# Will this change to a Trainium2 kernel pass its check?

The kernel runs 4 model parts in a row (aimv2, gmlpb, mamba370, rnnt) on the 8 cores of one Trainium2 chip. It is written with Tile and Bass and kept as a source tree under src/, which a build step joins into one file. The check builds it, runs it in the instruction-level simulator with the race detector on, and compares the outputs with a reference. The source before the change passes.

## The change

~~~diff
--- a/src/common/consts.py
+++ b/src/common/consts.py
@@ -12,6 +12,7 @@
     "scrap": (CONST + 5184, [128, 1], F32),
     "causalf": (CONST + 5504, [128, 128], F32),
     "onef": (CONST + 6016, [128, 1], F32),
+    "heads": (CONST + 6048, [12, 4], BF16),
 }
 def _fill(k, name, value):
     k.nc.gpsimd.memset(k[name][:], value)
@@ -33,6 +34,10 @@
     return _diagonals(k, "ident", 1.0)
 def rest(k):
     _fill(k, "onef", 1.0)
+    t, g = k["heads"][:], k.nc.gpsimd
+    k.pool.hold(g, k.pool(g.memset(t, 0.0)))
+    for shift in (0, -4, -8):
+        k.pool.hold(g, k.pool(g.affine_select(out=t, in_=t, compare_op=ALU.not_equal, fill=1.0, base=shift, pattern=[[-1, 4]], channel_multiplier=1)))
     _diagonals(k, "identf", 1.0)
     _diagonals(k, "fold", 1.0, 64)
     _diagonals(k, "fold4", 0.25, 32)
--- a/src/gmlpb/dense_out.py
+++ b/src/gmlpb/dense_out.py
@@ -27,7 +27,7 @@
         finished(k, "y1", (dve, c))
         warm(k, k.bank[4], 8)
         finished(k, "send4", (dve, norm_in(k, c, k.bank[6])))
+        tap_diagonals(k)
         for _ in down_first(k, 1, k.bank[4], 22):
             pass
-        tap_diagonals(k)
 
--- a/src/mamba370/mix.py
+++ b/src/mamba370/mix.py
@@ -9,7 +9,7 @@
         k, nc = self.k, self.k.nc
         bank = self.ring.take(nc.tensor)
         k.act.hold(nc.tensor, self.rows)
-        c = k.pe(nc.tensor.matmul(bank[:], k["identf"][0:4, h:h + 1].to_broadcast([4, 128]), k["run"][:], start=True, stop=True))
+        c = k.pe(nc.tensor.matmul(bank[:], k["heads"][:, h:h + 1].to_broadcast([12, 128]), k["run3"][:], start=True, stop=True))
         self.scaled[h] = (bank, c)
     def fade(self, h):
         k, nc, rc, i = self.k, self.k.nc, self.k["runc"], h % 2
--- a/src/mamba370/plan.py
+++ b/src/mamba370/plan.py
@@ -14,7 +14,8 @@
     "u": (W + 28672, [128, 4, T], BF16),
     "zs": (W + 9728, [128, 2, T], BF16),
     **{n: (EXTRA + 64 * i, [128, 4, 4], F32) for i, n in enumerate(("xb", "ab", "da", "runp"))},
-    "run": (W + 47872, [4, T], F32),
+    "parts": (EXTRA + 256, [128, 4, 12], BF16),
+    "run3": (W + 47872, [12, T], BF16),
     "th0": (W + 49920, [128, T], BF16),
     "th1": (W + 50944, [128, T], BF16),
     "runc": (W + 51968, [128, 4, 4], F32),
--- a/src/mamba370/sequence.py
+++ b/src/mamba370/sequence.py
@@ -32,6 +32,7 @@
         p.conv(1)
         k.dve.hold(nc.tensor, mix.columns)
         p.gate(0, k.bank[7])
+        mix.spread(2)
         mix.fade(1)
         mix.join(0)
         k.dve.hold(nc.tensor, got)
@@ -39,11 +40,10 @@
         vd = link.values(k, p.u[1], k.bank[1])
         mix.acc = k.bank[3:5]
         mix.product(0, vd)
-        mix.spread(2)
         mix.fade(2)
+        mix.spread(3)
         mix.join(1)
         mix.product(1, vd)
-        mix.spread(3)
         mix.fade(3)
         p.gate(1, k.bank[2])
         k.stream.release("wf", k.pe, k.pe.n)
--- a/src/mamba370/steps.py
+++ b/src/mamba370/steps.py
@@ -1,4 +1,4 @@
-from src.common.dims import ACT, ALU
+from src.common.dims import ACT, ALU, BF16
 from src.mamba370.config import DT, T
 def wide(t):
     return t.unsqueeze(1).to_broadcast([128, 4, 4])
@@ -24,17 +24,25 @@
     return dve(nc.vector.scalar_tensor_tensor(da[:], dt[:], -1.0, wide(k["hf"][:]), ALU.mult, ALU.mult))
 def running_sum(k, ready, bank, row_bank):
     nc, pe, act, dve = k.nc, k.pe, k.act, k.dve
-    da, runp = k["da"][:].rearrange("p r h -> p (r h)"), k["runp"]
+    da, runp, parts = k["da"][:].rearrange("p r h -> p (r h)"), k["runp"], k["parts"]
     dve.hold(nc.tensor, ready)
     nc.tensor.matmul(bank[:, 16:32], k["causalf"][:], da, start=True, stop=False, skip_group_check=True)
     for r in (3, 2, 1):
         last = nc.tensor.matmul(bank[:, 32 - 4 * r:32], k["onef"][:].to_broadcast([128, 128]), da[:, 0:4 * r], start=False, stop=r == 1, skip_group_check=True)
     pe.hold(nc.vector, pe(last))
-    c = dve(nc.vector.tensor_copy(runp[:], bank[:, 16:32].rearrange("p (r h) -> p r h", r=4)))
+    total = bank[:, 16:32].rearrange("p (r h) -> p r h", r=4)
+    dve(nc.vector.tensor_copy(parts[:, :, 0:4], total))
+    dve.hold(nc.vector)
+    dve(nc.vector.tensor_tensor(runp[:], total, parts[:, :, 0:4], ALU.subtract))
+    dve.hold(nc.vector)
+    dve(nc.vector.tensor_copy(parts[:, :, 4:8], runp[:]))
+    dve.hold(nc.vector)
+    c = dve(nc.vector.tensor_tensor(parts[:, :, 8:12], runp[:], parts[:, :, 4:8], ALU.subtract))
     dve.hold(nc.tensor, c)
+    rows = row_bank[:].bitcast(BF16)
     for r in range(4):
-        last = nc.tensor.transpose(row_bank[0:4, 128 * r:128 * r + 128], runp[:, r, :], k["identf"][:])
+        last = nc.tensor.transpose(rows[0:12, 128 * r:128 * r + 128], parts[:, r, :], k["ident"][:])
     pe.hold(nc.scalar, pe(last))
-    rows = act(nc.scalar.copy(k["run"][:], row_bank[0:4, 0:T]))
-    return rows, dve(nc.vector.tensor_scalar(k["runc"][:], bank[:, 16:32].rearrange("p (r h) -> p r h", r=4), -1.0, None, ALU.mult))
+    copied = act(nc.scalar.copy(k["run3"][:], rows[0:12, 0:T]))
+    return copied, dve(nc.vector.tensor_scalar(k["runc"][:], total, -1.0, None, ALU.mult))
 
--- a/src/schedule.py
+++ b/src/schedule.py
@@ -35,10 +35,9 @@
     exchange.send(k, (k["recv3"][:], k["send3"][:], "R f S q t -> S f R q t"))
     dense_out(k)
     exchange.send(k, (k["recv4"][:], k["send4"][:], "R p q l -> S p R q l"))
-    y1, = outputs.gather(k, ("y1_all", k["y1"][:]))
     sequence(k)
     exchange.send(k, (k["recv5"][:], k["send5"][:], "R p S f l -> S p R f l"))
-    first, rest = outputs.gather(k, ("y0_first", k["y0_0"][:]), ("y0_rest", k["y0_1"][:]))
+    y1, first, rest = outputs.gather(k, ("y1_all", k["y1"][:]), ("y0_first", k["y0_0"][:]), ("y0_rest", k["y0_1"][:]))
     last(k)
     outputs.store(k, outs[1], y1, ABC)
     y2, = outputs.gather(k, ("y2_all", k["y2"][:]))
~~~

## Review

The change adds tiles heads, parts and run3, and src/common/consts.py holds the constants. Which bytes do the constants occupy, and does 6048 in CONST lie clear of the neighbours of heads?

~~~text
$ cat -n src/common/consts.py | sed -n '1,43p'
1	from src.common.arena import CONST
2	from src.common.dims import ALU, BF16, F32, SEQ, STEPS
3	PLAN = {
4	    "ident": (CONST, [128, 128], BF16),
5	    "ones": (CONST + 256, [128, 128], BF16),
6	    "causal": (CONST + 512, [128, 128], BF16),
7	    "identf": (CONST + 768, [128, 128], F32),
8	    "sel": (CONST + 1280, [128, STEPS, 32], BF16),
9	    "eps": (CONST + 2944, [128, 1], F32),
10	    "fold": (CONST + 2976, [128, 128], F32),
11	    "fold4": (CONST + 4672, [128, 128], F32),
12	    "scrap": (CONST + 5184, [128, 1], F32),
13	    "causalf": (CONST + 5504, [128, 128], F32),
14	    "onef": (CONST + 6016, [128, 1], F32),
15	}
16	def _fill(k, name, value):
17	    k.nc.gpsimd.memset(k[name][:], value)
18	def _diagonals(k, name, fill, step=128):
19	    t, g = k[name][:], k.nc.gpsimd
20	    c = k.pool(g.memset(t, 0.0))
21	    k.pool.hold(g, c)
22	    for shift in range(step - 128, 128, step):
23	        c = k.pool(g.affine_select(out=t, in_=t, compare_op=ALU.not_equal, fill=fill, base=shift, pattern=[[-1, 128]], channel_multiplier=1))
24	        k.pool.hold(g, c)
25	    return c
26	def _causal(k, name):
27	    t, g = k[name][:], k.nc.gpsimd
28	    k.pool.hold(g, k.pool(g.memset(t, 1.0)))
29	    k.pool(g.affine_select(out=t, in_=t, compare_op=ALU.is_ge, fill=0.0, base=0, pattern=[[1, 128]], channel_multiplier=-1))
30	def first(k):
31	    _fill(k, "eps", 1e-5)
32	    _fill(k, "ones", 1.0)
33	    return _diagonals(k, "ident", 1.0)
34	def rest(k):
35	    _fill(k, "onef", 1.0)
36	    _diagonals(k, "identf", 1.0)
37	    _diagonals(k, "fold", 1.0, 64)
38	    _diagonals(k, "fold4", 0.25, 32)
39	    _causal(k, "causal")
40	    _causal(k, "causalf")
41	    t, g = k["sel"], k.nc.gpsimd
42	    k.pool.hold(g, k.pool(g.memset(t[:], 0.0)))
43	    k.pool(g.affine_select(out=t[:, :, 0:SEQ], in_=t[:, :, 0:SEQ], compare_op=ALU.not_equal, fill=1.0, base=0, pattern=[[-SEQ, STEPS], [-1, SEQ]], channel_multiplier=1))
~~~

The diff showed src/mamba370/plan.py with the tiles that the change replaces. Which offsets do run and runp have, and do parts and run3 overlap a neighbour in that plan?

~~~text
$ cat -n src/mamba370/plan.py | sed -n '1,38p'
1	from src.common.arena import EXTRA, RECV
2	from src.common.arena import WORK as W
3	from src.common.dims import AB, BF16, CORES, F32
4	from src.mamba370.config import DIM, T
5	PLAN = {
6	    "dtap": (W + 41728, [128, 16, 128], BF16),
7	    "hn": (W + 16896, [AB, 512], BF16),
8	    "mjunk": (W + 17920, [AB, 512], BF16),
9	    "send4": (W + 18944, [128, 4, AB], BF16),
10	    "mstats": (W + 64896, [128, 8], F32),
11	    "recv4": (RECV + 8704, [128, CORES, 4, AB], BF16),
12	    "mhT": (W + 20448, [128, 4, T], BF16),
13	    "pre": (W + 24544, [128, 4, 516], BF16),
14	    "u": (W + 28672, [128, 4, T], BF16),
15	    "zs": (W + 9728, [128, 2, T], BF16),
16	    **{n: (EXTRA + 64 * i, [128, 4, 4], F32) for i, n in enumerate(("xb", "ab", "da", "runp"))},
17	    "run": (W + 47872, [4, T], F32),
18	    "th0": (W + 49920, [128, T], BF16),
19	    "th1": (W + 50944, [128, T], BF16),
20	    "runc": (W + 51968, [128, 4, 4], F32),
21	    "dtc": (W + 52032, [128, 4, 4], F32),
22	    "vd": (W + 52096, [128, 4, 4, 64], BF16),
23	    "gtd": (W + 54144, [128, 4, 128], BF16),
24	    "gto": (W + 55168, [128, 768], BF16),
25	    "fdd0": (W + 56704, [128, 4, 128], BF16),
26	    "fdo0": (W + 57728, [128, 768], BF16),
27	    "fdo1": (W + 16896, [128, 768], BF16),
28	    "fdd1": (W + 18432, [128, 4, 128], BF16),
29	    "dg": (W + 59264, [128, 4, 128], F32),
30	    **{f"ltd{i}": (W + 61312 + 1024 * i, [128, 4, 128], BF16) for i in range(2)},
31	    **{f"lto{i}": (W + (63360 if i == 0 else 8192), [128, 768], BF16) for i in range(2)},
32	    "mix": (W + 6144, [128, T], F32),
33	    "send5": (EXTRA + 6144, [128, CORES, 2, AB], BF16),
34	    "recv5": (RECV + 12800, [128, CORES, 2, AB], BF16),
35	    "mg": (W + 24576, [128, 16, AB], BF16),
36	    "sq": (W + 26624, [128, 16, AB], BF16),
37	    "y2": (W + 22528, [AB, DIM], BF16),
38	}
~~~

The listings and the diff together show onef at CONST + 6016, then heads at CONST + 6048, and runp at EXTRA + 192 before parts at EXTRA + 256; T is not printed. Where do CONST, EXTRA and the regions behind them begin?

~~~text
$ cat -n src/common/arena.py | sed -n '1,19p'
1	from concourse import mybir
2	from src.common.dims import BF16, F32
3	KB = 1024
4	TOTAL = 206 * KB
5	CONST = 0
6	RECV = 6 * KB
7	WORK = 22 * KB
8	RING = 86 * KB
9	SLOT = 8 * KB
10	SLOTS = 14
11	EXTRA = RING + SLOT * SLOTS
12	class Arena:
13	    def __init__(self, nc):
14	        self.nc = nc
15	        self.slab = nc.alloc_sbuf_tensor("arena", [128, TOTAL], mybir.dt.uint8)
16	        self.base = 16512
17	        self.bank = [nc.alloc_psum_tensor(f"bank{b}", [128, 512], F32) for b in range(8)]
18	    def place(self, name, offset, shape, dtype=BF16):
19	        return self.nc.alloc_sbuf_tensor_at(name, list(shape), dtype, offset=self.base + offset)
~~~

The plan lines left open who else lies near parts. Which tiles in the whole of src are placed with CONST or EXTRA?

~~~text
$ grep -rnE 'EXTRA|CONST\b' src
src/aimv2/plan.py:2:from src.common.arena import CONST, EXTRA, RECV
src/aimv2/plan.py:24:    "send1b": (EXTRA + 6144, [128, 8, D], BF16),
src/aimv2/plan.py:25:    "mx": (CONST + 5216, [128, 10, 4], F32),
src/aimv2/plan.py:26:    "nm": (CONST + 5376, [128, 10], F32),
src/aimv2/plan.py:27:    "rinv": (CONST + 5440, [128, 12], F32),
src/common/arena.py:5:CONST = 0
src/common/arena.py:11:EXTRA = RING + SLOT * SLOTS
src/common/consts.py:1:from src.common.arena import CONST
src/common/consts.py:4:    "ident": (CONST, [128, 128], BF16),
src/common/consts.py:5:    "ones": (CONST + 256, [128, 128], BF16),
src/common/consts.py:6:    "causal": (CONST + 512, [128, 128], BF16),
src/common/consts.py:7:    "identf": (CONST + 768, [128, 128], F32),
src/common/consts.py:8:    "sel": (CONST + 1280, [128, STEPS, 32], BF16),
src/common/consts.py:9:    "eps": (CONST + 2944, [128, 1], F32),
src/common/consts.py:10:    "fold": (CONST + 2976, [128, 128], F32),
src/common/consts.py:11:    "fold4": (CONST + 4672, [128, 128], F32),
src/common/consts.py:12:    "scrap": (CONST + 5184, [128, 1], F32),
src/common/consts.py:13:    "causalf": (CONST + 5504, [128, 128], F32),
src/common/consts.py:14:    "onef": (CONST + 6016, [128, 1], F32),
src/common/vectors.py:2:from src.common.arena import CONST
src/common/vectors.py:8:    "rows": (CONST + 3488, [ROWS, 128], BF16),
src/common/vectors.py:9:    "cols": (CONST + 3744, [128, ROWS], F32),
src/common/vectors.py:10:    "urows": (CONST + 4032, [16, 96], BF16),
src/common/vectors.py:11:    "ucols": (CONST + 4224, [96, 16], F32),
src/common/vectors.py:12:    "skip": (CONST + 4288, [128, 2], BF16),
src/common/vectors.py:13:    "hdt": (CONST + 4320, [128, 2, 4], BF16),
src/common/vectors.py:14:    "hf": (CONST + 4352, [128, 4], F32),
src/common/vectors.py:15:    "h0": (CONST + 4384, [128, 128], BF16),
src/common/vectors.py:16:    "ghalf": (CONST + 4640, [128, 4], F32),
src/gmlpb/plan.py:1:from src.common.arena import EXTRA, RECV
src/gmlpb/plan.py:5:WPP = [W + 12352, W + 13888, W + 16640, W + 18176, *(EXTRA + 1536 * i for i in range(4))]
src/mamba370/plan.py:1:from src.common.arena import EXTRA, RECV
src/mamba370/plan.py:16:    **{n: (EXTRA + 64 * i, [128, 4, 4], F32) for i, n in enumerate(("xb", "ab", "da", "runp"))},
src/mamba370/plan.py:33:    "send5": (EXTRA + 6144, [128, CORES, 2, AB], BF16),
~~~

The plan lines gave offsets but not the order of use. In which order does the mamba370 section run project, running_sum, spread and product, and what holds stand between them?

~~~text
$ cat -n src/mamba370/sequence.py | sed -n '1,60p'
1	from src.aimv2.down import down_rest
2	from src.common.feed import Feed, warm
3	from src.common.section import behind, finished, section
4	from src.mamba370 import link
5	from src.mamba370.mix import Mix
6	from src.mamba370.project import Project, in_order
7	from src.mamba370.steps import running_sum, softplus, step_sizes
8	EXP = "exp_and_others"
9	def sequence(k):
10	    nc = k.nc
11	    with section(k, "mamba_sequence"):
12	        p = Project(k, k.bank[1:3], k.bank[3:5])
13	        for lane, c in in_order(k):
14	            lane.hold(nc.tensor, c)
15	        ready = step_sizes(k, k.bank[7])
16	        k.pe.hold(nc.sync)
17	        k.stream.issue("mwo10")
18	        nc.scalar.preload_act_table_set(EXP)
19	        p.tile(2, nc.vector, k.dve)
20	        ready = softplus(k, ready)
21	        p.tile(3, nc.scalar, k.act)
22	        p.tile(0, nc.vector, k.dve)
23	        mix = Mix(k, k.bank[5:7], running_sum(k, ready, k.bank[7], k.bank[0]))
24	        p.conv(2)
25	        p.tile(1, nc.scalar, k.act)
26	        mix.spread(0)
27	        p.conv(3)
28	        mix.fade(0)
29	        mix.spread(1)
30	        p.conv(0)
31	        got, copied = link.links(k, [(k.dve, p.u[3]), (k.act, mix.rows), *p.evac.values()], [k.bank[1], k.bank[2], k.bank[0]])
32	        p.conv(1)
33	        k.dve.hold(nc.tensor, mix.columns)
34	        p.gate(0, k.bank[7])
35	        mix.fade(1)
36	        mix.join(0)
37	        k.dve.hold(nc.tensor, got)
38	        k.act.hold(nc.tensor, copied)
39	        vd = link.values(k, p.u[1], k.bank[1])
40	        mix.acc = k.bank[3:5]
41	        mix.product(0, vd)
42	        mix.spread(2)
43	        mix.fade(2)
44	        mix.join(1)
45	        mix.product(1, vd)
46	        mix.spread(3)
47	        mix.fade(3)
48	        p.gate(1, k.bank[2])
49	        k.stream.release("wf", k.pe, k.pe.n)
50	        mix.join(2)
51	        first = mix.finish(0, nc.gpsimd, k.pool)
52	        mix.product(2, vd)
53	        warm(k, k.bank[0], 4)
54	        mix.join(3)
55	        mix.product(3, vd)
56	        end = mix.finish(1, nc.vector, k.dve)
57	        finished(k, "send5", (k.dve, end), (k.pool, first))
58	        behind(k)
59	        k.stream.issue("mwo11")
60	        Feed(down_rest(k, k.bank[0])).drain()
~~~

How does mix.py take a bank for spread, and which engine read frees that bank again?

~~~text
$ cat -n src/mamba370/mix.py | sed -n '1,59p'
1	from src.common.dims import A, AB, ACT, ALU, CORES, STEPS
2	from src.common.lanes import Ring
3	from src.mamba370.config import BEHIND, HEAD
4	class Mix:
5	    def __init__(self, k, banks, sums):
6	        self.k, self.ring, (self.rows, self.columns) = k, Ring(banks), sums
7	        self.scaled, self.read, self.exp, self.joined = {}, {}, {}, {}
8	    def spread(self, h):
9	        k, nc = self.k, self.k.nc
10	        bank = self.ring.take(nc.tensor)
11	        k.act.hold(nc.tensor, self.rows)
12	        c = k.pe(nc.tensor.matmul(bank[:], k["identf"][0:4, h:h + 1].to_broadcast([4, 128]), k["run"][:], start=True, stop=True))
13	        self.scaled[h] = (bank, c)
14	    def fade(self, h):
15	        k, nc, rc, i = self.k, self.k.nc, self.k["runc"], h % 2
16	        bank, c = self.scaled[h]
17	        k.pe.hold(nc.vector, c)
18	        k.dve.hold(nc.vector, self.columns)
19	        k.dve.hold(nc.scalar, self.columns)
20	        if h:
21	            k.act.hold(nc.vector, self.exp[h - 1][0])
22	        for a in range(4):
23	            last = nc.vector.tensor_scalar(k["dg"][:, a, :], bank[:, 128 * a:128 * a + 128], rc[:, a, h:h + 1], 0.0, ALU.add, ALU.min)
24	        n = k.dve(last)
25	        k.pe.hold(nc.scalar, c)
26	        k.dve.hold(nc.scalar, max(n, self.joined.get(h - 2, 0)))
27	        diag = k.act(nc.scalar.activation(k[f"fdd{i}"][:], k["dg"][:], ACT.Exp))
28	        for a, (lo, cols) in enumerate(BEHIND):
29	            last = nc.scalar.activation(k[f"fdo{i}"][:, lo:lo + cols], bank[:, 128 * a + 128:512], ACT.Exp, bias=rc[:, a, h:h + 1])
30	        self.exp[h] = (diag, k.act(last))
31	        self.ring.give((k.act, self.exp[h][1]))
32	    def join(self, h):
33	        k, nc, i = self.k, self.k.nc, h % 2
34	        k.act.hold(nc.vector, self.exp[h][1])
35	        if h > 1:
36	            k.pe.hold(nc.vector, self.read[h - 2])
37	        k.dve(nc.vector.tensor_tensor(k[f"ltd{i}"][:], k[f"fdd{i}"][:], k["gtd"][:], ALU.mult))
38	        self.joined[h] = k.dve(nc.vector.tensor_tensor(k[f"lto{i}"][:], k[f"fdo{i}"][:], k["gto"][:], ALU.mult))
39	    def product(self, h, ready):
40	        k, nc, i = self.k, self.k.nc, h % 2
41	        out = self.acc[h // 2][HEAD * i:HEAD * i + HEAD, :]
42	        k.dve.hold(nc.tensor, max(self.joined[h], ready))
43	        for a in range(4):
44	            last = nc.tensor.matmul(out[:, 128 * a:128 * a + 128], k["vd"][:, a, h, :], k[f"ltd{i}"][:, a, :], start=a == 0, stop=False, skip_group_check=True)
45	            if a < 3:
46	                lo, cols = BEHIND[a]
47	                last = nc.tensor.matmul(out[:, 128 * a + 128:512], k["vd"][:, a, h, :], k[f"lto{i}"][:, lo:lo + cols], start=False, stop=a == 2, skip_group_check=True)
48	        self.read[h] = k.pe(last)
49	    def finish(self, f, engine, lane):
50	        k, nc, mix, send, zs = self.k, self.k.nc, self.k["mix"], self.k["send5"], self.k["zs"]
51	        k.pe.hold(nc.vector, self.read[2 * f + 1])
52	        if f:
53	            k.pool.hold(nc.vector)
54	        c = k.dve(nc.vector.scalar_tensor_tensor(mix[:], k["u"][:, f, :], k["skip"][:, f:f + 1], self.acc[f][:], ALU.mult, ALU.add))
55	        k.dve.hold(engine, c)
56	        view = lambda t: t.rearrange("p (i c j) -> p c i j", i=STEPS, c=CORES)
57	        lane(engine.tensor_tensor(send[:, :, f, 0:A].rearrange("p c (i j) -> p c i j", i=STEPS), view(mix[:, 0:480]), view(zs[:, f, 0:480]), ALU.mult))
58	        view = lambda t: t.rearrange("p (c j) -> p c j", c=CORES)
59	        return lane(engine.tensor_tensor(send[:, :, f, A:AB], view(mix[:, 480:512]), view(zs[:, f, 480:512]), ALU.mult))
~~~

The diff showed the counters as k.pe, k.dve, k.act and k.pool with hold calls. What do a call and a hold of such a lane do, with and without a count?

~~~text
$ cat -n src/common/lanes.py | sed -n '1,31p'
1	class Lane:
2	    def __init__(self, tc, name):
3	        self.sem, self.n, self.seen = tc.alloc_semaphore(name), 0, {}
4	    def restart(self):
5	        self.n, self.seen = 0, {}
6	    def __call__(self, inst, by=1):
7	        inst.then_inc(self.sem, by)
8	        self.n += by
9	        return self.n
10	    def dma(self, inst):
11	        return self(inst, 16)
12	    def hold(self, engine, count=None):
13	        count = self.n if count is None else count
14	        if count > self.seen.get(engine.engine, 0):
15	            engine.wait_ge(self.sem, count)
16	            self.seen[engine.engine] = count
17	class Ring:
18	    def __init__(self, items):
19	        self.items, self.turn = list(items), -1
20	        self.credit = [None] * len(self.items)
21	    def restart(self):
22	        self.credit = [None] * len(self.items)
23	    def take(self, *engines):
24	        self.turn += 1
25	        credit = self.credit[self.turn % len(self.items)]
26	        for lane, count in credit or ():
27	            for engine in engines:
28	                lane.hold(engine, count)
29	        return self.items[self.turn % len(self.items)]
30	    def give(self, *credit, back=0):
31	        self.credit[(self.turn - back) % len(self.items)] = credit
~~~

Ring.give credits the slot of the latest take (lanes.py 30 and 31), and the new order takes for spread(2) before fade(1) gives: spread(3) then likely finds no credit for bank 6. The arena lines place RECV at 6144 and EXTRA at 202752, so heads at bytes 6048 to 6055 ends ahead of RECV; the grep showed gmlpb WPP and send1b in EXTRA. Where does y1 lie among the gmlpb tiles?

~~~text
$ cat -n src/gmlpb/plan.py | sed -n '1,23p'
1	from src.common.arena import EXTRA, RECV
2	from src.common.arena import WORK as W
3	from src.common.dims import ABC, BF16, CORES, F32
4	from src.gmlpb.config import DIM, HALF, T
5	WPP = [W + 12352, W + 13888, W + 16640, W + 18176, *(EXTRA + 1536 * i for i in range(4))]
6	PLAN = {
7	    **{f"wpp{i}": (WPP[i], [ABC, CORES, ABC], BF16) for i in range(8)},
8	    "y1": (W + 15552, [ABC, DIM], BF16),
9	    "wposT": (W + 20480, [ABC, CORES, T], BF16),
10	    "gs": (W + 41728, [ABC, HALF], BF16),
11	    "bs": (W + 44800, [ABC, HALF], BF16),
12	    "brow": (W + 47872, [128, HALF], BF16),
13	    "gxn": (W + 50976, [ABC, DIM], BF16),
14	    "ghT": (W + 52000, [128, 4, ABC], BF16),
15	    "gstats": (W + 52768, [ABC, 32], F32),
16	    "gv": (W + 52896, [ABC, HALF], F32),
17	    "send3": (W + 52896, [ABC, CORES, 2, ABC], BF16),
18	    "prod": (W + 55968, [ABC, 16, ABC], BF16),
19	    "gvn": (W + 59040, [ABC, HALF], BF16),
20	    "uT": (W + 62112, [ABC, 16, ABC], BF16),
21	    "recv2": (RECV + 2560, [ABC, CORES, 192], BF16),
22	    "recv3": (RECV + 5632, [ABC, CORES, 2, ABC], BF16),
23	}
~~~

The sequence lines showed section, finished and behind around the mamba370 work. How does a section order its tile accesses against other sections?

~~~text
$ cat -n src/common/section.py | sed -n '1,27p'
1	from contextlib import contextmanager
2	@contextmanager
3	def section(k, name):
4	    for lane in k.lanes:
5	        lane.restart()
6	    k.stream.restart()
7	    k.used, k.early, done = {}, {}, {}
8	    with k.tc.tile_critical(name=name, done=done):
9	        yield
10	        ends = [(lane, lane.n) for lane in k.lanes if lane.n and lane not in k.loose]
11	        for tensor_name, tensor in k.used.items():
12	            for lane, count in k.early.get(tensor_name, ends):
13	                done.setdefault((lane.sem, count), []).append(tensor[:])
14	        for lane in k.lanes:
15	            if lane.n:
16	                done.setdefault((lane.sem, lane.n), [])
17	    k.used = None
18	def finished(k, names, *at):
19	    for n in [names] if isinstance(names, str) else names:
20	        k.early[n] = at
21	def behind(k):
22	    t = k["scrap"]
23	    k.dve(k.nc.vector.memset(t[0:1, 0:1], 0.0))
24	    k.act(k.nc.scalar.copy(t[32:33, 0:1], k["eps"][32:33, :]))
25	    if k.pool.n:
26	        k.pool.hold(k.nc.gpsimd)
27	        k.pool(k.nc.gpsimd.memset(t[64:65, 0:1], 0.0))
~~~

The diff showed the changed chain of parts and run3 in steps.py. In the old file, which holds stand before the reads of bank 7 and of row_bank, and what is the sequence in softplus?

~~~text
$ cat -n src/mamba370/steps.py | sed -n '1,39p'
1	from src.common.dims import ACT, ALU
2	from src.mamba370.config import DT, T
3	def wide(t):
4	    return t.unsqueeze(1).to_broadcast([128, 4, 4])
5	def step_sizes(k, bank):
6	    nc, pe, act, dve = k.nc, k.pe, k.act, k.dve
7	    xb, ab = k["xb"], k["ab"]
8	    for r in range(4):
9	        for kt in range(4):
10	            last = nc.tensor.matmul(bank[:, 4 * r:4 * r + 4], k["mhT"][:, kt, 128 * r:128 * r + 128], k["wf"][:, kt, DT:DT + 4], start=kt == 0, stop=kt == 3)
11	    pe.hold(nc.vector, pe(last))
12	    c = dve(nc.vector.tensor_tensor(xb[:], bank[:, 0:16].rearrange("p (r h) -> p r h", r=4), wide(k["hdt"][:, 0, :]), ALU.add))
13	    dve.hold(nc.scalar, c)
14	    for func, extra in ((ACT.Abs, {}), (ACT.Exp, {"scale": -1.0}), (ACT.Ln, {"bias": 1.0})):
15	        act.hold(nc.scalar)
16	        c = act(nc.scalar.activation(ab[:], (xb if func is ACT.Abs else ab)[:], func, **extra))
17	    return c
18	def softplus(k, ready):
19	    nc, dve = k.nc, k.dve
20	    xb, ab, da, dt = k["xb"], k["ab"], k["da"], k["dtc"]
21	    k.act.hold(nc.vector, ready)
22	    dve(nc.vector.scalar_tensor_tensor(dt[:], xb[:], 0.0, ab[:], ALU.max, ALU.add))
23	    dve.hold(nc.vector)
24	    return dve(nc.vector.scalar_tensor_tensor(da[:], dt[:], -1.0, wide(k["hf"][:]), ALU.mult, ALU.mult))
25	def running_sum(k, ready, bank, row_bank):
26	    nc, pe, act, dve = k.nc, k.pe, k.act, k.dve
27	    da, runp = k["da"][:].rearrange("p r h -> p (r h)"), k["runp"]
28	    dve.hold(nc.tensor, ready)
29	    nc.tensor.matmul(bank[:, 16:32], k["causalf"][:], da, start=True, stop=False, skip_group_check=True)
30	    for r in (3, 2, 1):
31	        last = nc.tensor.matmul(bank[:, 32 - 4 * r:32], k["onef"][:].to_broadcast([128, 128]), da[:, 0:4 * r], start=False, stop=r == 1, skip_group_check=True)
32	    pe.hold(nc.vector, pe(last))
33	    c = dve(nc.vector.tensor_copy(runp[:], bank[:, 16:32].rearrange("p (r h) -> p r h", r=4)))
34	    dve.hold(nc.tensor, c)
35	    for r in range(4):
36	        last = nc.tensor.transpose(row_bank[0:4, 128 * r:128 * r + 128], runp[:, r, :], k["identf"][:])
37	    pe.hold(nc.scalar, pe(last))
38	    rows = act(nc.scalar.copy(k["run"][:], row_bank[0:4, 0:T]))
39	    return rows, dve(nc.vector.tensor_scalar(k["runc"][:], bank[:, 16:32].rearrange("p (r h) -> p r h", r=4), -1.0, None, ALU.mult))
~~~

The sequence lines showed link.links with banks 1, 2 and 0 and link.values with bank 1. Which tiles does link read and write, and which waits order bank 0 after the copy of the rows?

~~~text
$ cat -n src/mamba370/link.py | sed -n '1,33p'
1	from src.common.dims import ALU, BF16
2	from src.mamba370.config import BEHIND, T
3	def values(k, ready, bank):
4	    nc, pe, dve = k.nc, k.pe, k.dve
5	    dve.hold(nc.tensor, ready)
6	    ps = bank[:].bitcast(BF16)
7	    for r in range(4):
8	        for f in range(2):
9	            last = nc.tensor.transpose(ps[:, 256 * r + 128 * f:256 * r + 128 * f + 128], k["u"][:, f, 128 * r:128 * r + 128], k["ident"][:])
10	    pe.hold(nc.vector, pe(last))
11	    dve.hold(nc.vector)
12	    dt = k["dtc"][:].rearrange("p r h -> p (r h)").unsqueeze(2).to_broadcast([128, 16, 64])
13	    return dve(nc.vector.tensor_tensor(k["vd"][:].rearrange("p r h e -> p (r h) e"), ps.rearrange("p (g e) -> p g e", e=64), dt, ALU.mult))
14	def links(k, ready, banks):
15	    nc, pe, dve, act = k.nc, k.pe, k.dve, k.act
16	    for lane, c in ready:
17	        lane.hold(nc.tensor, c)
18	    places = ((banks[0], 0), (banks[1], 0), (banks[2], 0), (banks[1], 384))
19	    counts = {}
20	    for a in (0, 2, 1, 3):
21	        bank, at = places[a]
22	        t0 = 128 * a
23	        counts[a] = pe(nc.tensor.matmul(bank[:, at:at + T - t0], k["u"][:, 2, t0:t0 + 128], k["u"][:, 3, t0:T], start=True, stop=True))
24	    for a in (0, 2, 1, 3):
25	        bank, at = places[a]
26	        pe.hold(nc.vector, counts[3] if a == 1 else counts[a])
27	        last = dve(nc.vector.tensor_tensor(k["gtd"][:, a, :], bank[:, at:at + 128], k["causal"][:], ALU.mult))
28	    dve.hold(nc.scalar, last)
29	    for a in range(3):
30	        bank, at = places[a]
31	        lo, n = BEHIND[a]
32	        copied = act(nc.scalar.copy(k["gto"][:, lo:lo + n], bank[:, at + 128:at + 128 + n]))
33	    return last, copied
~~~

The diff moved tap_diagonals ahead of down_first in dense_out. What does dense_out run before it, and what could dtap overwrite while it is still read?

~~~text
$ cat -n src/gmlpb/dense_out.py | sed -n '1,32p'
1	from src.aimv2.down import down_first
2	from src.common.dims import ABC, ALU
3	from src.common.feed import warm
4	from src.common.section import finished, section
5	from src.mamba370.own import norm_in
6	from src.mamba370.weights import tap_diagonals
7	def dense_out(k):
8	    nc, pe, dve = k.nc, k.pe, k.dve
9	    with section(k, "gmlpb_out"):
10	        side, prod, y = k["recv3"][:].rearrange("p c q t -> p (c q) t"), k["prod"], k["y1"]
11	        for h in range(2):
12	            tiles = slice(8 * h, 8 * h + 8)
13	            c = dve(nc.vector.tensor_tensor(prod[:, tiles], side[:, tiles], k["uT"][:, tiles], ALU.mult))
14	            dve.hold(nc.tensor, c)
15	            if h == 0:
16	                dve.hold(nc.sync, c)
17	                k.stream.issue("mwo00")
18	            k.stream.ready(nc.tensor, f"wout{h}")
19	            for u in range(8 * h, 8 * h + 8):
20	                last = nc.tensor.matmul(k.bank[5][0:ABC, :], prod[:, u, :], k[f"wout{h}"][:, u % 8, :], start=u == 0, stop=False)
21	        row = slice(96, 97)
22	        c = pe(nc.tensor.matmul(k.bank[5][0:ABC, :], k["ones"][row, 0:ABC], k["brow"][row, 0:512], start=False, stop=True))
23	        for h in range(2):
24	            k.stream.release(f"wout{h}", pe, c)
25	        pe.hold(nc.vector, c)
26	        c = dve(nc.vector.tensor_tensor(y[:], k.bank[5][0:ABC, :], k["y0_0"][:, 0:512], ALU.add))
27	        finished(k, "y1", (dve, c))
28	        warm(k, k.bank[4], 8)
29	        finished(k, "send4", (dve, norm_in(k, c, k.bank[6])))
30	        for _ in down_first(k, 1, k.bank[4], 22):
31	            pass
32	        tap_diagonals(k)
~~~

The lines showed early counts taken before tap_diagonals. Is the unguarded write of spread(3) to bank 6 what stops the changed kernel?

## Verdict

1. mix.spread(2) moves ahead of fade(1). Ring.give credits the slot of the latest take (lanes.py 30, 31). Before, each fade(h) followed its own take, so spread(3) held ACT count exp[1].
2. Now the takes of spread(0), (1) and (2) are turns 0, 1 and 2. fade(1) gives at turn 2, so its credit lands on slot 0 (bank 5), where fade(2) replaces it. Slot 1 (bank 6) keeps None; spread(3), turn 3, takes bank 6 without a hold.
3. The other PE waits on rows and columns precede fade(1). product(0) holds the DVE up to vd, which orders the DVE reads of fade(1) (mix.py 23). The first DVE wait on exp[1] is in fade(2), behind vd. The ACT reads of bank 6 (mix.py 29) therefore stay unordered with the matmul of spread(3): a race, the heaviest risk.
4. heads: bytes 6048 to 6055, below RECV at 6144; three held selects set p % 4 == j. parts: EXTRA + 256 to 351. run3 fits where run lay. The DVE chain in running_sum is held.
5. dtap: 41728 to 45823, below brow at 47872; early counts precede it.
6. y1: 15552 to 16575, clear of the mamba370 tiles read.
7. Open: T of mamba370 was not read; likely harmless.

Forecast: data race.

## The check

~~~text
tile_stack_aimv2_gmlpb_mamba370_rnnt.py: 51 modules, 1929 lines
E   concourse.bass_interp.WorkerRaceCondition: Worker process crashed during simulation: 1 (exit code 1), 2 (exit code 1), 3 (exit code 1), 4 (exit code 1), 5 (exit code 1), 6 (exit code 1), 7 (exit code 1), 8 (exit code 1)
E   Worker 1 raised bass_rust.PsumBankConflict: PSUM bank conflict (core 0): PE WRITE(bank6) and the earlier Activation READ(bank6) both use PSUM bank 6, partitions 0-31, and nothing orders them: the earlier instruction is Activation instruction #148 and engine PE is only synchronized with Activation instructions through #144. Two engines may not access one 2048-byte PSUM bank within the same 32-partition quadrant at the same time, reads included and whether or not their bytes overlap (here partitions 0-127 on Activation and 0-127 on PE): the bank is one single-ported RAM per partition and the hardware does not arbitrate. On trn2 the NEFF runs to completion and NRT reports TRAINIUM_NC_ERROR_TYPE_PSUM_COLLISION (NRT_EXEC_COMPLETED_WITH_ERR, code 1004), a colliding read can return corrupted data and a colliding Activation or DVE write is mostly dropped; measured for every pairing of a PE write, an Activation read or write and a DVE read or write in one block, clean across quadrants and across banks. Order the two with a semaphore wait, or put them on different banks. (neuron-cc's sched
E   Prior Instruction I-2561 : ACT Activation out=[dt.bfloat16@timed_kernel/fdo1_2558_set+640:[[768, 128], [1, 128]]] in=[dt.float32@bank6_set+384:[[512, 128], [1, 128]], dt.float32@timed_kernel/runc_2458_set+9:[[16, 128], [1, 1]], 1, 0] func=ActivationFunctionType.Exp  update:S[act]++1 layer=timed_kernel
E   Current Instruction I-2600 :  PE Matmult out=[dt.float32@bank6_set:[[512, 128], [1, 512]]] in=[dt.bfloat16@timed_kernel/run3_2456_set:[[512, 12], [1, 512]], dt.bfloat16@timed_kernel/heads_504_set+3:[[4, 12], [0, 128]]] start_tensor_calc=True stop_tensor_calc=True tile_size=(32, 128) tile_position=(0, 0)  update:S[pe]++1 layer=timed_kernel
E   Prior READ AP: PhysicalAccessPattern(ap=[[512, 128], [1, 128]], offset=384, dtype=dt.float32, dynamic_ap_info=None, memref='bank6', memsetref='bank6_set', shape_register=None, bass_ap=None)
E   Current WRITE AP: PhysicalAccessPattern(ap=[[512, 128], [1, 512]], offset=0, dtype=dt.float32, dynamic_ap_info=None, memref='bank6', memsetref='bank6_set', shape_register=None, bass_ap=None)
E   Prior Instruction Traceback:
E     File "test_sim_stack_aimv2_gmlpb_mamba370_rnnt.py", line 1161, in test_tile_stack_aimv2_gmlpb_mamba370_rnnt
E       _rtest()
E     File "test_sim_stack_aimv2_gmlpb_mamba370_rnnt.py", line 867, in test_tile_stack_aimv2_gmlpb_mamba370_rnnt
E       _ret = tile_stack_aimv2_gmlpb_mamba370_rnnt_kernel(tc, ins, outs)
E     File "src/main.py:26, in tile_stack_aimv2_gmlpb_mamba370_rnnt_kernel
E       schedule__run(k)
E     File "src/schedule.py:38, in schedule__run
E       mamba370_sequence__sequence(k)
E     File "src/mamba370/sequence.py:36, in mamba370_sequence__sequence
E       mix.fade(1)
E     File "src/mamba370/mix.py:29, in fade
E       last = nc.scalar.activation(k[f"fdo{i}"][:, lo:lo + cols], bank[:, 128 * a + 128:512], common_dims__ACT.Exp, bias=rc[:, a, h:h + 1])
E   Current Instruction Traceback:
E     File "test_sim_stack_aimv2_gmlpb_mamba370_rnnt.py", line 1161, in test_tile_stack_aimv2_gmlpb_mamba370_rnnt
E       _rtest()
E     File "test_sim_stack_aimv2_gmlpb_mamba370_rnnt.py", line 867, in test_tile_stack_aimv2_gmlpb_mamba370_rnnt
E       _ret = tile_stack_aimv2_gmlpb_mamba370_rnnt_kernel(tc, ins, outs)
E     File "src/main.py:26, in tile_stack_aimv2_gmlpb_mamba370_rnnt_kernel
E       schedule__run(k)
E     File "src/schedule.py:38, in schedule__run
E       mamba370_sequence__sequence(k)
E     File "src/mamba370/sequence.py:44, in mamba370_sequence__sequence
E       mix.spread(3)
E     File "src/mamba370/mix.py:12, in spread
E       c = k.pe(nc.tensor.matmul(bank[:], k["heads"][:, h:h + 1].to_broadcast([12, 128]), k["run3"][:], start=True, stop=True))
E   (The other workers' errors are in this exception's `raised`, and on stderr.)
1 failed
~~~

## Finding the cause

The run answered yes: a PsumBankConflict on bank 6 between ACT of fade(1), mix.py line 29, and PE of spread(3), with PE synchronized through Activation 144 and the read being 148. Ring.give has a parameter back that names an earlier take. Does crediting the slot of the head itself end the conflict, and does the rest then pass?

The message names the PE write of bank 6 by spread(3) (sequence.py 44, mix.py 12) and the earlier ACT read of bank 6 by fade(1) (sequence.py 36, mix.py 29), with PE synchronized through Activation 144 and not 148. Ring.give credits the slot of the latest take unless back is passed (lanes.py 30, 31), and mix.py 31 passes none. The change put mix.spread(2) ahead of mix.fade(1), so the give of fade(1) comes at turn 2 and credits slot 0, bank 5. Slot 1, bank 6, keeps None, and the take of spread(3) at turn 3 holds nothing. len(self.scaled) - 1 is the latest turn, so back = len(self.scaled) - 1 - h names the take of head h: 3 - 1 - 1 = 1 for fade(1).

~~~diff
--- a/src/mamba370/mix.py
+++ b/src/mamba370/mix.py
@@ -28,7 +28,7 @@
         for a, (lo, cols) in enumerate(BEHIND):
             last = nc.scalar.activation(k[f"fdo{i}"][:, lo:lo + cols], bank[:, 128 * a + 128:512], ACT.Exp, bias=rc[:, a, h:h + 1])
         self.exp[h] = (diag, k.act(last))
-        self.ring.give((k.act, self.exp[h][1]))
+        self.ring.give((k.act, self.exp[h][1]), back=len(self.scaled) - 1 - h)
     def join(self, h):
         k, nc, i = self.k, self.k.nc, h % 2
         k.act.hold(nc.vector, self.exp[h][1])
~~~

The kernel likely passes: spread(3) now holds the ACT count of fade(1) before it writes bank 6, and fade(0), fade(2) and fade(3) keep back = 0. The merged gather remains a part that no run has yet shown.

~~~text
tile_stack_aimv2_gmlpb_mamba370_rnnt.py: 51 modules, 1929 lines
Relative error of output 0 in the simulator: 3.386e-03
Relative error of output 1 in the simulator: 5.303e-03
Relative error of output 2 in the simulator: 7.127e-03
Relative error of output 3 in the simulator: 8.396e-03
1 passed
~~~

## Why

In src/mamba370/sequence.py the change puts mix.spread(2) ahead of mix.fade(1). Ring.give in src/common/lanes.py credits the slot of the latest take unless back is passed, so fade(1), giving at turn 2, credited slot 0, bank 5. Slot 1, bank 6, kept None, and the take of spread(3) at turn 3 held nothing. The run stopped with PsumBankConflict: the PE write of bank 6 by spread(3) against Activation read #148 by fade(1), with PE synchronized only through #144. With back=len(self.scaled) - 1 - h in src/mamba370/mix.py as the one further edit, the changed kernel passed, which isolates the misplaced credit. Across these versions, the check passed where the credit of fade(1) lay in bank 6's slot, and spread(3) met the conflict where it lay in bank 5's.

Read before the verdict: src/common/consts.py:1-43, src/mamba370/plan.py:1-38, src/common/arena.py:1-19, src/mamba370/sequence.py:1-60, src/mamba370/mix.py:1-59, src/common/lanes.py:1-31, src/gmlpb/plan.py:1-23, src/common/section.py:1-27, src/mamba370/steps.py:1-39, src/mamba370/link.py:1-33, src/gmlpb/dense_out.py:1-32.
